# Will this change to a Trainium2 kernel pass its check?

The kernel runs 3 model parts in a row (gemma1b, dsv2, olmo1) on the 8 cores of one Trainium2 chip. It is written with Tile and Bass and kept as a source tree under src/, which a build step joins into one file. The check builds it, runs it in the instruction-level simulator with the race detector on, and compares the outputs with a reference. The source before the change passes.

## The change

~~~diff
--- a/src/main.py
+++ b/src/main.py
@@ -25,7 +25,7 @@
     with tc.tile_critical(name="all", done=done):
         schedule.run(k)
         done.update(k.finished.done())
-    store = lambda out, in_: nc.sync.dma_start(out=out, in_=in_, cond=k.sp_pid == 0, max_dma_last_dim=2304)
+    store = lambda out, in_: nc.sync.dma_start(out=out, in_=in_, cond=k.sp_pid == 0, max_dma_last_dim=768)
     store(outs[0][0:128, :], k.sb["y0_rows0"][:])
     store(outs[0][128:256, 0:768], k.sb["y0_rows1"][:])
     store(outs[0][128:256, 768:1152], k.sb["y0_rows2"][:])
--- a/src/olmo1/attend.py
+++ b/src/olmo1/attend.py
@@ -1,6 +1,6 @@
 from src.common.kit import ACT, ALU, F32
-from src.common.ops import act_copy, activate, copy, mm, rowmax, ts, tt, turn
-from src.olmo1.config import BY_DVE, GROUPS, PAIRS, SCALE, slot
+from src.common.ops import activate, copy, mm, rowmax, ts, tt, turn
+from src.olmo1.config import PAIRS, SCALE, slot
 def scores(k, first, last, bank):
     k.pe.wait(k.m["o_q"], k.m["o_kT"], k.banks.free[bank] if first == 0 else None)
     for pair in range(first, last):
@@ -31,28 +31,15 @@
     a = tt(dve, total[:], total[:], e_new[:], ALU.add)
     dve.wait(a)
     a = dve.done(k.nc.vector.reciprocal(total[:], total[:]))
-    dve.wait(a, k.m["o_mask"])
-    own = sb.tiny("o_own", [PAIRS, 8], F32)
-    a = k.m["o_own"] = tt(dve, own[:], sb["o_mask"][:], total[:].to_broadcast([PAIRS, 8]), ALU.mult)
-    spread = sb["o_pb"][:].rearrange("p (i s q) -> p i s q", i=8, s=8)
-    e = sb["o_e"][:].rearrange("p (q i) -> p i q", i=8)
-    k.act.wait(a)
-    for s in range(BY_DVE, 8):
-        k.m["o_p act"] = activate(k, spread[:, :, s, :], e, ACT.Copy, scale=own[:, s : s + 1])
     dve.wait(a)
-    k.m["o_p"] = tt(dve, spread[:, :, 0:BY_DVE, :], e.unsqueeze(2).to_broadcast([PAIRS, 8, BY_DVE, 16]),
-                    own[:, 0:BY_DVE].unsqueeze(1).unsqueeze(3).to_broadcast([PAIRS, 8, BY_DVE, 16]), ALU.mult)
+    k.m["o_p"] = ts(dve, sb["o_p"][:], sb["o_e"][:], total[:], ALU.mult)
     k.m["o_w_new"] = tt(dve, w[:], e_new[:], total[:], ALU.mult)
-def turn_probs(k, banks, new_bank):
+def turn_probs(k, bank, new_bank):
     sb = k.sb
-    for n, (bank, lane) in enumerate(zip(banks, (k.dve, k.act))):
-        k.pe.wait(k.m["o_p"], k.m["o_p act"], k.banks.free[bank])
-        for i in range(4):
-            src = sb["o_pb"][:, 128 * (4 * n + i) : 128 * (4 * n + i) + 128]
-            t = turn(k, k.banks.turn(bank, 128, PAIRS, PAIRS * i), src, k.c["ident"][0:PAIRS, 0:PAIRS], mark=i == 3)
-        lane.wait(t)
-        out, src = sb["o_pT"][:, 4 * n : 4 * n + 4, :].rearrange("p i c -> p (i c)"), k.banks.turn(bank, 128, 4 * PAIRS)
-        k.m["o_pT", n] = k.banks.free[bank] = act_copy(k, out, src) if n else copy(lane, out, src)
+    k.pe.wait(k.m["o_p"], k.banks.free[bank])
+    t = turn(k, k.banks.turn(bank, 128, PAIRS), sb["o_p"][:], k.c["ident"][0:PAIRS, 0:PAIRS], mark=True)
+    k.dve.wait(t)
+    k.m["o_pT"] = k.banks.free[bank] = copy(k.dve, sb["o_pT"][:], k.banks.turn(bank, 128, PAIRS))
     k.pe.wait(k.m["o_w_new"], k.banks.free[new_bank])
     w = k.banks.acc(new_bank, 128, PAIRS)
     t = mm(k, w, sb["o_w_new"][:].to_broadcast([PAIRS, 128]), sb["ident_f"][0:PAIRS, 0:PAIRS], True, True, mark=True)
@@ -60,13 +47,12 @@
     k.m["o_new v"] = k.banks.free[new_bank] = tt(k.dve, sb["o_qxk"][:], sb["o_vT"][:], w, ALU.mult)
 def mix(k, part, bank):
     sb, out = k.sb, k.banks.acc(bank, 128, PAIRS)
-    of_group = lambda a, g: a.rearrange("p (h b) -> p h b", h=2)[:, :, 4 * g : 4 * g + 4]
-    k.pe.wait(k.m["o_pT", 0], k.m["o_pT", 1], None if part else k.banks.free[bank])
-    for g in range(8, GROUPS) if part else range(8):
-        k.pe.wait(k.m["o_v", g // 2])
-        v = sb["o_v0"][:, 8 * g : 8 * g + 8, :] if g < 8 else sb[f"o_v{g // 2 - 3}"][:, 8 * (g % 2) : 8 * (g % 2) + 8, :]
-        for i in range(8):
-            t = mm(k, of_group(out, g), v[:, i, :], of_group(sb["o_pT"][:, i, :], g), i == 0, i == 7, mark=i == 7)
+    pairs = [pair for pair in range(PAIRS) if (slot(pair) >= 64) == bool(part)]
+    k.pe.wait(k.m["o_pT"], [k.m["o_v", i] for i in ((4, 5) if part else range(4))], None if part else k.banks.free[bank])
+    for pair in pairs:
+        s = slot(pair)
+        v = sb["o_v0"][:, s, :] if s < 64 else sb[f"o_v{s // 16 - 3}"][:, s % 16, :]
+        t = mm(k, out[:, pair : pair + 1], v, sb["o_pT"][:, pair : pair + 1], True, True, mark=pair == pairs[-1])
     if part:
         k.dve.wait(k.m["o_new v"], t)
         a = k.banks.free[bank] = tt(k.dve, sb["o_q"][:], out, sb["o_qxk"][:], ALU.add)
--- a/src/olmo1/config.py
+++ b/src/olmo1/config.py
@@ -1,6 +1,5 @@
 BATCH, D, PAIRS = 48, 2048, 96
 SCALE = 0.088388348
-GROUPS, BY_DVE = 12, 5
 def slot(pair):
     return 2 * (pair % 48) + pair // 48
 
--- a/src/olmo1/inputs.py
+++ b/src/olmo1/inputs.py
@@ -1,15 +1,16 @@
 from src.common.stream import tiles
-def _by_eights(cache, out, first, count):
-    rows = cache[first // 2 : first // 2 + 4 * count].rearrange("b h s e -> (b h s) e").rearrange("(g p i) e -> p g (i e)", p=128, i=8)
-    return out.rearrange("p (g i) e -> p g (i e)", g=count), rows
+def _slots(cache, first, count):
+    return cache[first // 2 : (first + count) // 2].rearrange("b h s e -> s (b h) e")
 def load_keys(k, n, after=()):
-    k.m["keys", n] = k.stream.load(*_by_eights(k.ins["olmo1_k_past"], k.sb["o_kT"][:, 32 * n : 32 * n + 32, :], 32 * n, 4), after)
+    rows = k.ins["olmo1_k_past"][16 * n : 16 * n + 16].rearrange("b h s e -> (b h s) e").rearrange("(g p i) e -> p g (i e)", p=128, i=8)
+    out = k.sb["o_kT"][:, 32 * n : 32 * n + 32, :].rearrange("p (g i) e -> p g (i e)", g=4)
+    k.m["keys", n] = k.stream.load(out, rows, after)
 def load_projection(k, i, after):
     w = k.ins[f"olmo1_w_{'qkv'[i]}"]
     k.m["o_w", i] = [k.stream.load(k.sb["o_w"][:, i, k0 : k0 + 8], tiles(w, k0, k0 + 8), after) for k0 in (0, 8)]
 def load_values(k, part, after=()):
     out = k.sb["o_v0"][:, 16 * part : 16 * part + 16, :] if part < 4 else k.sb[f"o_v{part - 3}"][:]
-    k.m["o_v", part] = k.stream.load(*_by_eights(k.ins["olmo1_v_past"], out, 16 * part, 2), after)
+    k.m["o_v", part] = k.stream.load(out, _slots(k.ins["olmo1_v_past"], 16 * part, 16), after)
 def load_wo(k, after):
     k.m["o_wo"] = k.stream.load(k.sb["o_wo"][:], tiles(k.ins["olmo1_w_o"], 0, 16), after)
 
--- a/src/olmo1/plan.py
+++ b/src/olmo1/plan.py
@@ -9,10 +9,9 @@
     row("D", 36864, ("o_v1", [128, 16, 128], BF))
     at = row("D", 46272, ("o_v2", [128, 16, 128], BF), ("o_wo", [128, 16, 256], BF))
     assert at == 58560
-    at = row("D", 40960, ("o_e", [96, 128], F32), ("o_qk", [128, 4, 48], BF),
+    at = row("D", 40960, ("o_e", [96, 128], F32), ("o_p", [96, 128], BF), ("o_pT", [128, 96], BF), ("o_qk", [128, 4, 48], BF),
              ("o_vT", [128, 96], F32), ("o_q", [128, 96], BF), ("o_qxk", [128, 96], F32))
     assert at <= 43712
-    at = row("D", 25632, ("o_cg", [128, 16, 48], BF), ("o_pb", [96, 1024], BF), ("o_pT", [128, 8, 96], BF))
-    assert at <= 31232
+    row("D", 25632, ("o_cg", [128, 16, 48], BF))
     row("D", 31232, ("o_s", [128, 96], F32))
 
--- a/src/olmo1/project.py
+++ b/src/olmo1/project.py
@@ -1,4 +1,4 @@
-from src.common.kit import ALU, BF, F32, X
+from src.common.kit import ALU, BF, F32
 from src.common.norms import column_sums, over_tiles, over_tokens, squares
 from src.common.ops import copy, mm, rsqrt, stt, ts, tt
 def prepare(k):
@@ -8,9 +8,6 @@
     a = ts(dve, temp[:], k.c["ident"], k.g["cos"], ALU.mult)
     dve.wait(a)
     k.m["o_rot"] = stt(dve, sb.tiny("o_rot", [128, 128], BF)[:], k.c["swap128"], k.g["sin"], temp[:], ALU.mult, ALU.add)
-    mask = sb.tiny("o_mask", [96, 8], F32)
-    by_slot = k.c["ident"][0:96, 0:96].rearrange("p (h m j) -> p j h m", h=2, j=4)
-    k.m["o_mask"] = dve.done(k.nc.vector.tensor_reduce(out=mask[:].rearrange("p (j h) -> p j h", h=2), in_=by_slot, axis=X, op=ALU.add))
     k.pool.wait(k.pool.last)
     k.m["ones_f"] = k.pool.done(k.nc.gpsimd.memset(sb.tiny("ones_f", [128, 1], F32)[:], 1.0))
 def send(k):
--- a/src/phases/last.py
+++ b/src/phases/last.py
@@ -56,21 +56,20 @@
     mlp.product(k, 1)
     act_tables.use(k, "exp")
     rows.rows(k, 0, 5)
-    k.finished.output(k.pool, "y1_0")
     project.center(k, 4)
     turn_keys(k, (6, 7), 10, 11, on_act=True)
     project.project(k, 5)
     project.token_scales(k, 4)
     down(1, 0, part=(0, 2))
     project.rotate(k, 4, 5)
-    for name in ("y0_0", "y0_1", "y0_2"):
+    for name in ("y0_0", "y0_1", "y0_2", "y1_0"):
         k.finished.output(k.sp, name)
     attend.scores(k, 0, 96, 4)
     attend.turn_scores(k, 4, 5, 6)
     attend.softmax(k, 5, 6)
     down(1, 0, part=(2, 4))
     down(1, 1, part=(0, 2))
-    attend.turn_probs(k, (5, 7), 6)
+    attend.turn_probs(k, 5, 6)
     attend.mix(k, 0, 4)
     attend.mix(k, 1, 4)
     down(1, 1, part=(2, 4))
~~~

## Review

The change rewrites the value load of olmo1, the softmax tail, the probability turn and the mix, drops o_pb and o_mask, and moves the y1_0 output to another queue. This look asks how main.py stores outputs and runs the schedule.

~~~text
$ cat -n src/main.py | sed -n '1,60p'
1	from src.common.kit import BF, Kit
2	from src.dsv2 import plan as dsv2_plan
3	from src.gemma1b import plan as gemma_plan
4	from src.olmo1 import plan as olmo1_plan
5	from src import schedule
6	ALL = ("core_a", "core_b", "hbm")
7	HEADS = ("core_a", "core_b")
8	def input_shard_spec():
9	    return {
10	        "gemma1b_w_q": (None, HEADS), "gemma1b_w_o": (HEADS, None), "gemma1b_w_gate": (None, ALL), "gemma1b_w_up": (None, ALL), "gemma1b_w_down": (ALL, None),
11	        "dsv2_w_q": (None, ALL), "dsv2_w_lift": (None, ALL), "dsv2_w_o": (None, ALL), "dsv2_g_m": (ALL,),
12	        "dsv2_w_gate": (None, ALL), "dsv2_w_up": (None, ALL), "dsv2_w_down": (ALL, None),
13	        "olmo1_w_q": (None, ALL), "olmo1_w_k": (None, ALL), "olmo1_w_v": (None, ALL), "olmo1_w_o": (None, ALL),
14	        "olmo1_k_past": (None, ALL, None, None), "olmo1_v_past": (None, ALL, None, None),
15	    }
16	def tile_stack_gemma1b_dsv2_olmo1_kernel(tc, ins, outs):
17	    nc = tc.nc
18	    k = Kit(tc, ins, outs)
19	    gemma_plan.place(k)
20	    dsv2_plan.place(k)
21	    olmo1_plan.place(k)
22	    shapes = {"y0_2": [8, 16, 1152], "y1_0": [128, 8, 256], "y1_1a": [128, 8, 128], "y1_1b": [128, 8, 128], "y2": [48, 8, 256]}
23	    rows = k.rows = {name: nc.dram_tensor(f"rows_{name}", shape, BF, addr_space="Shared") for name, shape in shapes.items()}
24	    done = {}
25	    with tc.tile_critical(name="all", done=done):
26	        schedule.run(k)
27	        done.update(k.finished.done())
28	    store = lambda out, in_: nc.sync.dma_start(out=out, in_=in_, cond=k.sp_pid == 0, max_dma_last_dim=2304)
29	    store(outs[0][0:128, :], k.sb["y0_rows0"][:])
30	    store(outs[0][128:256, 0:768], k.sb["y0_rows1"][:])
31	    store(outs[0][128:256, 768:1152], k.sb["y0_rows2"][:])
32	    store(outs[0][256:384, :], rows["y0_2"].rearrange("r i d -> (r i) d"))
33	    store(outs[1][0:128, :], rows["y1_0"].rearrange("p r c -> p (r c)"))
34	    halves = outs[1][128:256, :].rearrange("p (r i c) -> p i r c", r=8, i=2)
35	    store(halves[:, 0], rows["y1_1a"][:, :, :])
36	    store(outs[2][:, :], rows["y2"].rearrange("p r c -> p (r c)"))
37	    store(halves[:, 1], rows["y1_1b"][:, :, :])
~~~

The run sits in one tile_critical block whose done dictionary comes from k.finished, and the stores follow on nc.sync with max_dma_last_dim=2304. This look asks how last.py orders the phase the change edits.

~~~text
$ cat -n src/phases/last.py | sed -n '1,80p'
1	from src.common import act_tables
2	from src.dsv2 import mlp, out, rows
3	from src.gemma1b import finish
4	from src.olmo1 import attend, inputs, project
5	from src.olmo1 import out as o_out
6	from src.phases.keys import turn_keys
7	from src.phases.mlp import UP
8	def dsv2_mlp_and_olmo1(k):
9	    up = lambda g, j: mlp.up_tile(k, g, j, UP[j % 2])
10	    def down(g, *quads, banks=(0, 1, 2, 3), part=(0, 4)):
11	        for n in quads:
12	            mlp.down(k, g, n // 2, n % 2, banks[n], n % 2 == 1 or g == 1 and n == 0, *part)
13	    def first_tile(g, bank):
14	        ready = mlp.up_products(k, g, 0, UP[0])
15	        out.end_scales(k, g, bank)
16	        mlp.up_scale(k, g, 0, UP[0], ready)
17	    act_tables.use(k, "silu")
18	    out.start_scales(k, 0)
19	    first_tile(0, 5)
20	    for n in range(3):
21	        inputs.load_keys(k, n, k.m["up done", 2])
22	    for j in range(1, 5):
23	        up(0, j)
24	    out.w_o(k, 1, 4)
25	    out.residual(k, 1, 4)
26	    up(0, 5)
27	    out.send(k, 1, 5)
28	    for i in range(3):
29	        inputs.load_projection(k, i, [k.m["rows", "y0_0"], k.m["rows", "y0_1"], k.m["down 1", 2]])
30	    for part in (0, 1):
31	        inputs.load_values(k, part, [k.m["query", 1, 1], k.m["kn", 1, 1], k.m["d_v", 1]])
32	    for part in (2, 3):
33	        inputs.load_values(k, part, k.m["d_out", 1])
34	    mlp.silu(k, 0)
35	    mlp.product(k, 0)
36	    project.prepare(k)
37	    finish.turn_rows(k, 2, (6, 7))
38	    turn_keys(k, (4, 5), 0, 1, on_act=True)
39	    down(0, 0, 1, 2, 3, banks=(6, 7, 4, 5))
40	    for part in (4, 5):
41	        inputs.load_values(k, part, k.m["y0 read"])
42	    inputs.load_wo(k, k.m["d_mix", 1].read)
43	    turn_keys(k, (4, 5), 2, 3)
44	    out.start_scales(k, 1)
45	    turn_keys(k, (7, 4), 4, 5, on_act=True)
46	    first_tile(1, 6)
47	    up(1, 1), up(1, 2)
48	    turn_keys(k, (5,), 6)
49	    mlp.finish(k, 0, 7)
50	    project.send(k)
51	    up(1, 3)
52	    turn_keys(k, (4, 5), 7)
53	    up(1, 4), up(1, 5)
54	    mlp.silu(k, 1)
55	    turn_keys(k, (4, 5), 8, 9)
56	    mlp.product(k, 1)
57	    act_tables.use(k, "exp")
58	    rows.rows(k, 0, 5)
59	    k.finished.output(k.pool, "y1_0")
60	    project.center(k, 4)
61	    turn_keys(k, (6, 7), 10, 11, on_act=True)
62	    project.project(k, 5)
63	    project.token_scales(k, 4)
64	    down(1, 0, part=(0, 2))
65	    project.rotate(k, 4, 5)
66	    for name in ("y0_0", "y0_1", "y0_2"):
67	        k.finished.output(k.sp, name)
68	    attend.scores(k, 0, 96, 4)
69	    attend.turn_scores(k, 4, 5, 6)
70	    attend.softmax(k, 5, 6)
71	    down(1, 0, part=(2, 4))
72	    down(1, 1, part=(0, 2))
73	    attend.turn_probs(k, (5, 7), 6)
74	    attend.mix(k, 0, 4)
75	    attend.mix(k, 1, 4)
76	    down(1, 1, part=(2, 4))
77	    down(1, 2, 3)
78	    mlp.finish(k, 1, 6, (0,))
79	    rows.rows(k, 1, 5, (0,))
80	    o_out.w_o(k, 4)
~~~

The store code and the order in last.py up to line 80 are known. This look asks where finished, its output method and its done method are defined and used across src.

~~~text
$ grep -rnE 'finished|class Finished|def output|max_dma_last_dim' src
src/main.py:27:        done.update(k.finished.done())
src/main.py:28:    store = lambda out, in_: nc.sync.dma_start(out=out, in_=in_, cond=k.sp_pid == 0, max_dma_last_dim=2304)
src/phases/last.py:59:    k.finished.output(k.pool, "y1_0")
src/phases/last.py:67:        k.finished.output(k.sp, name)
src/schedule.py:9:        k.finished.output(k.act, name)
src/schedule.py:11:    k.finished.end()
src/common/finished.py:1:class Finished:
src/common/finished.py:3:        self.k, self.sem = k, k.tc.alloc_semaphore("finished")
src/common/finished.py:6:    def output(self, lane, name):
src/common/kit.py:5:from src.common.finished import Finished
src/common/kit.py:27:        self.finished = Finished(self)
src/common/stream.py:15:        sp.eng.dma_start(out=out, in_=in_, **({"max_dma_last_dim": run} if run else {})).then_inc(self.ring[slot], 16)
~~~

The last.py lines show the load triggers and bank order; finished lives in src/common/finished.py and is also used at schedule.py line 9. This look asks what output, end and done wait for and increment.

~~~text
$ cat -n src/common/finished.py | sed -n '1,60p'
1	class Finished:
2	    def __init__(self, k):
3	        self.k, self.sem = k, k.tc.alloc_semaphore("finished")
4	        self.lanes = (k.pe, k.act, k.dve, k.pool, k.sp)
5	        self.landed = {}
6	    def output(self, lane, name):
7	        sem = self.landed[name] = self.k.tc.alloc_semaphore(f"landed_{name}")
8	        lane.wait(self.k.m["rows", name])
9	        lane.eng.nop().then_inc(sem, 1)
10	    def end(self):
11	        for lane in self.lanes:
12	            lane.eng.nop().then_inc(self.sem, 1)
13	    def done(self):
14	        k = self.k
15	        inside = {"y0_0": ["y0_rows0"], "y0_1": ["y0_rows1", "y0_rows2"]}
16	        names = {n: sorted(set().union(*map(k.sb.sharing, inside[n]))) for n in inside}
17	        rows = {n: [k.sb[s][:] for s in names[n]] if n in names else [k.rows[n][:]] for n in self.landed}
18	        rest = [k.sb[n][:] for n in sorted(k.sb.used.difference(*names.values()))] + [b[:] for b in k.banks.f32]
19	        return {(sem, 1): rows[n] for n, sem in self.landed.items()} | {(self.sem, len(self.lanes)): rest}
~~~

This look asks how attend.py before the change computes scores, softmax, probabilities and mix.

~~~text
$ cat -n src/olmo1/attend.py | sed -n '1,80p'
1	from src.common.kit import ACT, ALU, F32
2	from src.common.ops import act_copy, activate, copy, mm, rowmax, ts, tt, turn
3	from src.olmo1.config import BY_DVE, GROUPS, PAIRS, SCALE, slot
4	def scores(k, first, last, bank):
5	    k.pe.wait(k.m["o_q"], k.m["o_kT"], k.banks.free[bank] if first == 0 else None)
6	    for pair in range(first, last):
7	        k.m["o_S"] = mm(k, k.banks.acc(bank, 128, 1, pair), k.sb["o_kT"][:, slot(pair), :], k.sb["o_q"][:, pair : pair + 1], True, True, mark=pair == last - 1)
8	def turn_scores(k, s_bank, bank, new_bank):
9	    sb = k.sb
10	    k.dve.wait(k.m["o_S"])
11	    a = k.banks.free[s_bank] = copy(k.dve, sb["o_s"][:], k.banks.acc(s_bank, 128, PAIRS))
12	    k.pe.wait(k.m["o_qxk"], k.m["ones_f"], k.banks.free[new_bank])
13	    k.m["o_new"] = mm(k, k.banks.acc(new_bank, PAIRS, 1), sb["o_qxk"][:], sb["ones_f"][:], True, True, mark=True)
14	    k.pe.wait(a, k.m["ident_f"], k.banks.free[bank])
15	    k.m["o_s"] = turn(k, k.banks.acc(bank, PAIRS, 128), sb["o_s"][:], sb["ident_f"][:], mark=True)
16	def softmax(k, bank, new_bank):
17	    sb, dve = k.sb, k.dve
18	    s, new = k.banks.acc(bank, PAIRS, 128), k.banks.acc(new_bank, PAIRS, 1)
19	    top, e_new, total, w = (sb.tiny(f"o_{n}", [PAIRS, 1], F32) for n in ("top", "e_new", "total", "w_new"))
20	    dve.wait(k.m["o_s"], k.m["o_new"])
21	    a = rowmax(k, top[:], s)
22	    dve.wait(a)
23	    a = tt(dve, top[:], top[:], new, ALU.max)
24	    dve.wait(a)
25	    a = ts(dve, top[:], top[:], -SCALE, ALU.mult)
26	    k.act.wait(a)
27	    activate(k, sb["o_e"][:], s, ACT.Exp, scale=SCALE, bias=top[:], accum=total[:])
28	    a = activate(k, e_new[:], new, ACT.Exp, scale=SCALE, bias=top[:])
29	    k.banks.free[bank] = k.banks.free[new_bank] = a
30	    dve.wait(a)
31	    a = tt(dve, total[:], total[:], e_new[:], ALU.add)
32	    dve.wait(a)
33	    a = dve.done(k.nc.vector.reciprocal(total[:], total[:]))
34	    dve.wait(a, k.m["o_mask"])
35	    own = sb.tiny("o_own", [PAIRS, 8], F32)
36	    a = k.m["o_own"] = tt(dve, own[:], sb["o_mask"][:], total[:].to_broadcast([PAIRS, 8]), ALU.mult)
37	    spread = sb["o_pb"][:].rearrange("p (i s q) -> p i s q", i=8, s=8)
38	    e = sb["o_e"][:].rearrange("p (q i) -> p i q", i=8)
39	    k.act.wait(a)
40	    for s in range(BY_DVE, 8):
41	        k.m["o_p act"] = activate(k, spread[:, :, s, :], e, ACT.Copy, scale=own[:, s : s + 1])
42	    dve.wait(a)
43	    k.m["o_p"] = tt(dve, spread[:, :, 0:BY_DVE, :], e.unsqueeze(2).to_broadcast([PAIRS, 8, BY_DVE, 16]),
44	                    own[:, 0:BY_DVE].unsqueeze(1).unsqueeze(3).to_broadcast([PAIRS, 8, BY_DVE, 16]), ALU.mult)
45	    k.m["o_w_new"] = tt(dve, w[:], e_new[:], total[:], ALU.mult)
46	def turn_probs(k, banks, new_bank):
47	    sb = k.sb
48	    for n, (bank, lane) in enumerate(zip(banks, (k.dve, k.act))):
49	        k.pe.wait(k.m["o_p"], k.m["o_p act"], k.banks.free[bank])
50	        for i in range(4):
51	            src = sb["o_pb"][:, 128 * (4 * n + i) : 128 * (4 * n + i) + 128]
52	            t = turn(k, k.banks.turn(bank, 128, PAIRS, PAIRS * i), src, k.c["ident"][0:PAIRS, 0:PAIRS], mark=i == 3)
53	        lane.wait(t)
54	        out, src = sb["o_pT"][:, 4 * n : 4 * n + 4, :].rearrange("p i c -> p (i c)"), k.banks.turn(bank, 128, 4 * PAIRS)
55	        k.m["o_pT", n] = k.banks.free[bank] = act_copy(k, out, src) if n else copy(lane, out, src)
56	    k.pe.wait(k.m["o_w_new"], k.banks.free[new_bank])
57	    w = k.banks.acc(new_bank, 128, PAIRS)
58	    t = mm(k, w, sb["o_w_new"][:].to_broadcast([PAIRS, 128]), sb["ident_f"][0:PAIRS, 0:PAIRS], True, True, mark=True)
59	    k.dve.wait(t, k.m["o_vT"], k.m["o_qxk"])
60	    k.m["o_new v"] = k.banks.free[new_bank] = tt(k.dve, sb["o_qxk"][:], sb["o_vT"][:], w, ALU.mult)
61	def mix(k, part, bank):
62	    sb, out = k.sb, k.banks.acc(bank, 128, PAIRS)
63	    of_group = lambda a, g: a.rearrange("p (h b) -> p h b", h=2)[:, :, 4 * g : 4 * g + 4]
64	    k.pe.wait(k.m["o_pT", 0], k.m["o_pT", 1], None if part else k.banks.free[bank])
65	    for g in range(8, GROUPS) if part else range(8):
66	        k.pe.wait(k.m["o_v", g // 2])
67	        v = sb["o_v0"][:, 8 * g : 8 * g + 8, :] if g < 8 else sb[f"o_v{g // 2 - 3}"][:, 8 * (g % 2) : 8 * (g % 2) + 8, :]
68	        for i in range(8):
69	            t = mm(k, of_group(out, g), v[:, i, :], of_group(sb["o_pT"][:, i, :], g), i == 0, i == 7, mark=i == 7)
70	    if part:
71	        k.dve.wait(k.m["o_new v"], t)
72	        a = k.banks.free[bank] = tt(k.dve, sb["o_q"][:], out, sb["o_qxk"][:], ALU.add)
73	        k.m["o_mix"] = k.exchange.gather(sb["o_mix"][:].rearrange("p r h b -> p r (h b)"), sb["o_q"][:], "R p f -> S p R f", after=[a])
~~~

The output of y1_0 waits for the mark named rows y1_0, and that wait moves from pool to sp. This look asks how the exchange sets its marks and which engines it uses.

~~~text
$ cat -n src/common/exchange.py | sed -n '1,80p'
1	from concourse import mybir
2	from src.common.lanes import Mark
3	F32 = mybir.dt.float32
4	class Exchange:
5	    def __init__(self, k):
6	        self.k, self.sends = k, 0
7	        self.all_read = []
8	    def _send(self, after, out, in_, **word):
9	        pool = self.k.pool
10	        pool.wait(after)
11	        n, self.sends = self.sends, self.sends + 1
12	        arrived, read = self.k.tc.alloc_semaphore(f"arrived{n}"), self.k.tc.alloc_semaphore(f"read{n}")
13	        trigger = pool.eng.remote_dma_broadcast_einops(out, in_, remote_sem=arrived, local_sem=read, **word)
14	        mark = Mark(arrived, trigger.ins.remote_sem_inc())
15	        mark.read = Mark(read, pool.eng.remote_dma_broadcast_local_sem_inc)
16	        mark.ready = after
17	        self.all_read.append(mark.read)
18	        return mark
19	    def prime(self):
20	        sb = self.k.sb
21	        if "prime_src" not in sb.tensors:
22	            self.k.m["prime_src"] = self.k.pool.done(self.k.nc.gpsimd.memset(sb.tiny("prime_src", [128, 2], F32)[:], 0.0))
23	        landing = sb.tiny(f"prime{self.sends}", [128, 8, 2], F32)
24	        self.all_read.append(self.gather(landing[:], sb["prime_src"][:], "R p c -> S p R c", after=[self.k.m["prime_src"]]))
25	    def gather(self, out, in_, word=None, after=()):
26	        return self._send(after, out, in_, repeat=word or "R p f -> S R p f")
27	    def scatter(self, out, in_, word, after=()):
28	        return self._send(after, out, in_, rearrange=word)
~~~

The scores in attend.py have natural position order only if the turn of the keys restores it. This look asks what turn_keys calls in src/phases/keys.py.

~~~text
$ grep -rnE . src/phases/keys.py
1:from src.olmo1 import keys
2:def turn_keys(k, banks, *parts, on_act=False):
3:    for i, n in enumerate(parts):
4:        keys.turn_part(k, n, banks[i % len(banks)], on_act or i % 2 == 1)
~~~

The new row at D 40960 ends at 43264 by the shapes: 512 for o_e, 256 for o_p, 192 for o_pT, 384 for o_qk, 384 for o_vT, 192 for o_q, 384 for o_qxk. This look asks which gemma1b tiles reach D 40960 to 43264.

~~~text
$ cat -n src/gemma1b/plan.py | sed -n '1,50p'
1	from src.common.kit import BF, F32
2	from src.gemma1b.config import EACH, FF, GROUPS, KT, OWN, PAD
3	BLOCK = 8704
4	def place(k):
5	    row = k.sb.row
6	    row("A", 0, ("x_tok", [128, 3, 1152], BF), ("xT", [128, 9, 384], BF), ("w_k", [128, 9, 256], BF), ("w_v", [128, 9, 256], BF),
7	        ("w_q", [128, 9, 256], BF), ("w_o", [128, 2, 1152], BF),
8	        *((f"w_{way}{a}", [128 - 64 * a, 1152], BF) for way in ("src", "dst") for a in (0, 1)))
9	    row("B", 0, ("w_gate", [128, KT * FF + PAD], BF), ("w_up", [128, KT * FF + PAD], BF), ("w_down", [128, 7, 1152], BF))
10	    row("B", 24576, *((f"y0_side{g}", [128, KT, 128], BF) for g in (0, 1)))
11	    row("D", 43712, ("y0_rows0", [128, 1152], BF))
12	    row("D", 58560, ("y0_rows1", [128, 768], BF))
13	    row("D", 59840, ("pairs", [128, 64], BF), ("pairs8", [64, 32], BF))
14	    k.sb.tiny("y0_rows2", [128, 384], BF)
15	    row("C", 22656, ("junk", [128, 3, 1152], BF), ("x48", [48, 1152], BF))
16	    at = row("D", 0, ("mask", [128, 2, 384], BF), ("cos", [128, 3, 128], BF), ("sin", [128, 3, 128], BF), ("head_gains", [1, 512], BF),
17	             ("ck", [128, 3, 256], F32), ("sk", [128, 3, 256], F32), ("cq", [128, 2, 256], F32), ("sq", [128, 2, 256], F32),
18	             ("kT", [128, 2, 384], BF), ("qT", [128, 2, 192], BF), ("v", [128, 3, 256], BF), ("t1", [128, 2, 256], F32),
19	             ("t2", [128, 2, 256], F32), ("kr", [128, 3, 256], BF), ("prob", [128, 2, 384], F32), ("probn", [128, 2, 384], BF),
20	             ("probT", [128, 3, 192], BF))
21	    at = row("D", at, ("mixT", [128, 2, 192], BF), ("cos_q", [128, 2, 128], BF), ("sin_q", [128, 2, 128], BF))
22	    assert at <= 32768
23	    at = row("D", 32768, ("xo", [128, KT, OWN], BF), ("x1", [128, KT, OWN], F32), ("nsq", [128, KT, OWN], BF), ("yg", [128, KT, OWN], F32))
24	    for g in range(GROUPS):
25	        at = row("D", at, (f"h_src{g}", [128, KT, EACH], BF), (f"yr_src{g}", [128, KT + 2, EACH], BF))
26	    at = row("D", at, ("y0_tok", [16, 1152], BF))
27	    assert at <= 43712
28	    for g in range(GROUPS):
29	        row("D", BLOCK * g + 4096, (f"y_src{g}", [128, 1152], BF), (f"y_dst{g}", [128, 1152], BF))
30	    row("D", BLOCK * 2, ("hT2", [128, 8, KT, EACH], BF), ("hid2", [128, 7, 128], BF), ("gate2", [128, 7, 128], BF))
31	    at = row("D", 43712, *((f"hT{g}", [128, 8, KT, EACH], BF) for g in (0, 1)), *((f"hid{g}", [128, 7, 128], BF) for g in (0, 1)),
32	             ("act1", [128, 2, 128], BF))
33	    assert at <= 58304
~~~

The grep on keys.py showed that turn_keys calls keys.turn_part of src/olmo1/keys.py, so the order of scores was not shown. This look asks which order of positions the turned keys have.

~~~text
$ cat -n src/olmo1/keys.py | sed -n '1,40p'
1	from src.common.ops import act_copy, copy, turn
2	def turn_part(k, n, bank, on_act):
3	    keys = k.sb["o_kT"][:, 8 * n : 8 * n + 8, :]
4	    k.pe.wait(k.m["keys", n // 4], k.banks.free[bank])
5	    for i in range(8):
6	        t = turn(k, k.banks.turn(bank, 128, 128, 128 * i), keys[:, i, :], k.c["ident"], mark=i == 7)
7	    out, src = keys.rearrange("p s (q i) -> p s q i", i=8), k.banks.turn(bank, 128, 1024).rearrange("p (i s q) -> p s q i", i=8, s=8)
8	    lane = k.act if on_act else k.dve
9	    lane.wait(t)
10	    e = k.banks.free[bank] = act_copy(k, out, src) if on_act else copy(k.dve, out, src)
11	    k.m.setdefault("o_kT", []).append(e)
~~~

The exchange sends from pool and gives arrived marks. The pool wait at last.py line 59 stood ahead of later pool sends. This look asks for the sends in src.

~~~text
$ grep -rnE 'exchange\.|EACH =|EACH, |OWN =|OWN, |PAD = |KT, |KT = |"y0 read"|stream\.load|k\.pool|gpsimd|y1T|y1_first' src
src/olmo1/inputs.py:6:    k.m["keys", n] = k.stream.load(*_by_eights(k.ins["olmo1_k_past"], k.sb["o_kT"][:, 32 * n : 32 * n + 32, :], 32 * n, 4), after)
src/olmo1/inputs.py:9:    k.m["o_w", i] = [k.stream.load(k.sb["o_w"][:, i, k0 : k0 + 8], tiles(w, k0, k0 + 8), after) for k0 in (0, 8)]
src/olmo1/inputs.py:12:    k.m["o_v", part] = k.stream.load(*_by_eights(k.ins["olmo1_v_past"], out, 16 * part, 2), after)
src/olmo1/inputs.py:14:    k.m["o_wo"] = k.stream.load(k.sb["o_wo"][:], tiles(k.ins["olmo1_w_o"], 0, 16), after)
src/olmo1/project.py:14:    k.pool.wait(k.pool.last)
src/olmo1/project.py:15:    k.m["ones_f"] = k.pool.done(k.nc.gpsimd.memset(sb.tiny("ones_f", [128, 1], F32)[:], 1.0))
src/olmo1/project.py:17:    k.m["y1T"] = k.exchange.gather(k.sb["y1T"][:].rearrange("p r m t -> p r (m t)"), k.sb["y1_first"][:].rearrange("p m t -> p (m t)"), "R p f -> S p R f",
src/olmo1/project.py:20:    sb, y = k.sb, k.sb["y1T"][:].rearrange("p r m t -> p (r m) t")
src/olmo1/project.py:21:    mean, t = column_sums(k, bank, [y[:, j, :] for j in range(16)], sb["over2048"][:], [k.m["y1T"], k.m["over2048"]])
src/olmo1/project.py:22:    k.dve.wait(k.m["y1T"], t)
src/olmo1/project.py:49:    dve.wait(k.m["o_qkv"], k.m["o_scale"], k.m["y0 read"])
src/olmo1/plan.py:7:    row("A", 44160, ("y1T", [128, 8, 2, 48], BF))
src/olmo1/plan.py:8:    row("D", 46016, ("y1_first", [128, 2, 48], BF))
src/olmo1/attend.py:73:        k.m["o_mix"] = k.exchange.gather(sb["o_mix"][:].rearrange("p r h b -> p r (h b)"), sb["o_q"][:], "R p f -> S p R f", after=[a])
src/olmo1/out.py:19:    k.m["rows", "y2"] = k.exchange.gather(k.rows["y2"][:, :, :], tok[:], "R p c -> S p R c", after=[a])
src/gemma1b/config.py:2:KT = 9
src/gemma1b/config.py:3:OWN = 48
src/gemma1b/config.py:8:PAD = 128 * 7 - FF
src/gemma1b/config.py:10:GROUPS, EACH = 3, 16
src/gemma1b/inputs.py:5:from src.gemma1b.config import FF, GROUPS, HIDDEN, KT, PAD, PARTS, WINDOW
src/gemma1b/inputs.py:19:    k.m["x"].append(k.stream.load(k.sb["x_tok"][:, 2, :], k.ins["gemma1b_x"][256:384, :]))
src/gemma1b/inputs.py:27:    k.m[name] = k.stream.load(*_by_row(k, name), after)
src/gemma1b/inputs.py:35:    k.m["x48"] = [k.stream.load(x48[16 * g : 16 * g + 16, :], x[bass.ds(k.sp_pid * 16 + 128 * g, 16), :]) for g in range(GROUPS)]
src/gemma1b/inputs.py:37:    k.m["w_o"] = k.stream.load(k.sb["w_o"][:], tiles(k.ins["gemma1b_w_o"], 0, 2))
src/gemma1b/inputs.py:41:    k.m.setdefault((name, part), []).append(k.stream.load(out, tiles(k.ins[f"gemma1b_{name}"], k0, k1)[:, :, c0:c1], after))
src/gemma1b/inputs.py:45:        k.m.setdefault("w_down", []).append(k.stream.load(k.sb["w_down"][:, k0:full, :], tiles(down, k0, full), after))
src/gemma1b/inputs.py:47:        k.m.setdefault("w_down", []).append(k.stream.load(k.sb["w_down"][0:n, 6, :], down[768:864, :], after))
src/gemma1b/inputs.py:50:        k.m["pad"] = k.pool.done(k.nc.gpsimd.memset(k.sb[name][:, KT * FF : KT * FF + PAD], 0.0))
src/gemma1b/inputs.py:57:    c, own = Batch(k, k.pool, "gemma_own"), bass.ds(k.pool_pid % 2, 1)
src/gemma1b/inputs.py:64:    c, own, mask = Batch(k, k.pool, "gemma_mask"), bass.ds(k.pool_pid % 2, 1), inline(k, "gemma_mask", masks())
src/gemma1b/mlp.py:3:from src.gemma1b.config import EACH, FF, HIDDEN, KT
src/gemma1b/mlp.py:53:        k.m["y", g] = k.exchange.scatter(sb[f"y_dst{g}"][:], src[:], "R (S t) c -> S (R t) c", after=[k.m["y part", g, i] for i in range(3)])
src/gemma1b/turn_x.py:4:from src.gemma1b.config import EPS, KT, OWN
src/gemma1b/turn_x.py:73:        t = turn(k, k.banks.turn(bank, 128, OWN, OWN * kt), k.sb["x48"][:, 128 * kt : 128 * kt + 128], k.c["ident"][0:48, 0:48], mark=kt == KT - 1)
src/gemma1b/plan.py:2:from src.gemma1b.config import EACH, FF, GROUPS, KT, OWN, PAD
src/gemma1b/plan.py:10:    row("B", 24576, *((f"y0_side{g}", [128, KT, 128], BF) for g in (0, 1)))
src/gemma1b/plan.py:23:    at = row("D", 32768, ("xo", [128, KT, OWN], BF), ("x1", [128, KT, OWN], F32), ("nsq", [128, KT, OWN], BF), ("yg", [128, KT, OWN], F32))
src/gemma1b/plan.py:25:        at = row("D", at, (f"h_src{g}", [128, KT, EACH], BF), (f"yr_src{g}", [128, KT + 2, EACH], BF))
src/gemma1b/plan.py:30:    row("D", BLOCK * 2, ("hT2", [128, 8, KT, EACH], BF), ("hid2", [128, 7, 128], BF), ("gate2", [128, 7, 128], BF))
src/gemma1b/plan.py:31:    at = row("D", 43712, *((f"hT{g}", [128, 8, KT, EACH], BF) for g in (0, 1)), *((f"hid{g}", [128, 7, 128], BF) for g in (0, 1)),
(99 lines in all)
~~~

The listing was cut off at 40 of 99 lines, so the list of sends is not complete. This look asks in src/dsv2/mlp.py what down and finish wait for, since sends follow the removed pool wait.

~~~text
$ cat -n src/dsv2/mlp.py | sed -n '1,80p'
1	from src.common.kit import ACT, ALU
2	from src.common.ops import act_copy, activate, copy, mm, tt
3	from src.dsv2.config import EACH, FF, GROUPS, HIDDEN
4	def _product(k, g, j, w, bank):
5	    h0 = HIDDEN[j][0]
6	    k.pe.wait(k.m["d_pad"], k.m[w], k.m["xg", g], k.banks.free[bank])
7	    for kt in range(16):
8	        t = mm(k, k.banks.acc(bank, 128, EACH), k.sb[w][:, FF * kt + h0 : FF * kt + h0 + 128], k.sb[f"xg{g}"][:, kt // 2, 128 * (kt % 2) : 128 * (kt % 2) + 128],
9	               kt == 0, kt == 15, mark=kt == 15)
10	    return t
11	def zero_rows(k):
12	    for g in range(GROUPS):
13	        for rows in (slice(32, 64), slice(64, 128)):
14	            k.pool.wait(k.pool.last)
15	            k.m["d_zeros"] = k.pool.done(k.nc.gpsimd.memset(k.sb[f"d_hid{g}"][rows, 5, :], 0.0))
16	def up_products(k, g, j, banks):
17	    return [_product(k, g, j, w, bank) for w, bank in zip(("d_gate", "d_up"), banks)]
18	def up_scale(k, g, j, banks, ready):
19	    sb, size = k.sb, HIDDEN[j][1]
20	    for t, bank, out in zip(ready, banks, (sb["d_a"], sb[f"d_hid{g}"])):
21	        k.dve.wait(t, k.m["r2", g], k.m.get(("d_hid", 0)) if g else None, k.m["d_zeros"])
22	        k.m["d_ab", g] = k.banks.free[bank] = tt(k.dve, out[0:size, j, :], k.banks.acc(bank, size, EACH), sb["r2"][0:size, EACH * g : EACH * g + EACH], ALU.mult)
23	def up_tile(k, g, j, banks):
24	    up_scale(k, g, j, banks, up_products(k, g, j, banks))
25	def _parts(j0, j1):
26	    return [(slice(0, 128), slice(j0, min(j1, 5)))] * (j0 < 5) + [(slice(0, HIDDEN[-1][1]), slice(5, 6))] * (j1 == 6)
27	def silu(k, g, j0=0, j1=6):
28	    k.act.wait(k.m["d_ab", g])
29	    for rows, tiles in _parts(j0, j1):
30	        a = k.sb["d_a"][rows, tiles, :]
31	        k.m["d_silu", g] = activate(k, a, a, ACT.Silu)
32	def product(k, g, j0=0, j1=6):
33	    k.dve.wait(k.m["d_silu", g])
34	    for rows, tiles in _parts(j0, j1):
35	        hid = k.sb[f"d_hid{g}"][rows, tiles, :]
36	        k.m["d_hid", g] = tt(k.dve, hid, k.sb["d_a"][rows, tiles, :], hid, ALU.mult)
37	def down(k, g, i, quad, bank, on_act, s0=0, s1=4):
38	    sb, src, dst = k.sb, k.sb[f"d_y_src{g}"], k.sb[f"d_y_dst{g}"]
39	    y = k.banks.acc(bank, 128, 4 * EACH).rearrange("p (s t) -> p s t", s=4)
40	    k.pe.wait(k.m["d_down"], k.m["d_hid", g], k.banks.free[bank] if s0 == 0 else None)
41	    for s in range(s0, s1):
42	        m = 2 * (4 * quad + s) + i
43	        for j in range(6):
44	            t = mm(k, y[:, s, :], sb["d_down"][:, j, 128 * m : 128 * m + 128], sb[f"d_hid{g}"][:, j, :], j == 0, j == 5, mark=j == 5)
45	    if s1 < 4:
46	        return
47	    lane = k.act if on_act else k.dve
48	    lane.wait(t)
49	    out = src[:, 4 * quad : 4 * quad + 4, i, :]
50	    e = k.banks.free[bank] = act_copy(k, out, y) if on_act else copy(k.dve, out, y)
51	    k.m["d_y part", g, i, quad] = e
52	    if quad and g:
53	        k.m["d_y", g, i] = k.exchange.scatter(dst[:, :, i, :], src[:, :, i, :], "R p S t -> S p R t", after=[k.m["d_y part", g, i, 0], e])
54	    elif quad and i:
55	        parts = [k.m["d_y part", g, a, b] for a in (0, 1) for b in (0, 1)]
56	        k.m["d_y", g, 0] = k.m["d_y", g, 1] = k.exchange.scatter(dst[:], src[:], "R p S i t -> S p R i t", after=[*parts, k.m["d_mix", 1]])
57	def finish(k, g, bank, tiles=(0, 1)):
58	    sb, count = k.sb, len(tiles)
59	    y, tile_ = k.banks.acc(bank, 128, count * EACH), slice(tiles[0], tiles[-1] + 1)
60	    k.pe.wait([k.m["d_y", g, i] for i in tiles], k.banks.free[bank])
61	    for r in range(8):
62	        t = mm(k, y, k.c["ident"], sb[f"d_y_dst{g}"][:, r, tile_, :], r == 0, r == 7, mark=r == 7)
63	    k.dve.wait(t)
64	    cols, y = slice(EACH * g, EACH * g + EACH), y.rearrange("p (i t) -> p i t", i=count)
65	    if g == 0:
66	        k.m["y1 first"] = tt(k.dve, sb["y1_first"][:], y[:, :, 0:48], sb["x2"][:, :, 0:48], ALU.add)
67	    e = k.banks.free[bank] = tt(k.dve, sb["y1b"][:, tile_, cols], y, sb["x2"][:, tile_, cols], ALU.add)
68	    for i in tiles:
69	        k.m["y1b", g, i] = e
~~~

Sends after line 59 follow PE work behind mlp.finish, which waits for the d_y arrivals. The D places are computed from KT 9, OWN 48, EACH 16: y0_tok spans 39872 to 42176 and crosses the new o_p, o_pT and o_qk. This look asks what project.py waits for before it writes o_qk, o_vT, o_q and o_qxk.

~~~text
$ cat -n src/olmo1/project.py | sed -n '1,80p'
1	from src.common.kit import ALU, BF, F32, X
2	from src.common.norms import column_sums, over_tiles, over_tokens, squares
3	from src.common.ops import copy, mm, rsqrt, stt, ts, tt
4	def prepare(k):
5	    sb, dve = k.sb, k.dve
6	    temp = sb.tiny("o_rot_t", [128, 128], F32)
7	    dve.wait(k.m["tables"], k.m["gains"])
8	    a = ts(dve, temp[:], k.c["ident"], k.g["cos"], ALU.mult)
9	    dve.wait(a)
10	    k.m["o_rot"] = stt(dve, sb.tiny("o_rot", [128, 128], BF)[:], k.c["swap128"], k.g["sin"], temp[:], ALU.mult, ALU.add)
11	    mask = sb.tiny("o_mask", [96, 8], F32)
12	    by_slot = k.c["ident"][0:96, 0:96].rearrange("p (h m j) -> p j h m", h=2, j=4)
13	    k.m["o_mask"] = dve.done(k.nc.vector.tensor_reduce(out=mask[:].rearrange("p (j h) -> p j h", h=2), in_=by_slot, axis=X, op=ALU.add))
14	    k.pool.wait(k.pool.last)
15	    k.m["ones_f"] = k.pool.done(k.nc.gpsimd.memset(sb.tiny("ones_f", [128, 1], F32)[:], 1.0))
16	def send(k):
17	    k.m["y1T"] = k.exchange.gather(k.sb["y1T"][:].rearrange("p r m t -> p r (m t)"), k.sb["y1_first"][:].rearrange("p m t -> p (m t)"), "R p f -> S p R f",
18	                                     after=[k.m["y1 first"]])
19	def center(k, bank):
20	    sb, y = k.sb, k.sb["y1T"][:].rearrange("p r m t -> p (r m) t")
21	    mean, t = column_sums(k, bank, [y[:, j, :] for j in range(16)], sb["over2048"][:], [k.m["y1T"], k.m["over2048"]])
22	    k.dve.wait(k.m["y1T"], t)
23	    k.m["o_cg"], k.m["o_sq"] = [], []
24	    for i in (slice(0, 8), slice(8, 16)):
25	        c = k.banks.free[bank] = tt(k.dve, sb["o_c"][:, i, :], y[:, i, :], over_tiles(mean, 8), ALU.subtract)
26	        k.dve.wait(c)
27	        k.m["o_cg"].append(tt(k.dve, sb["o_cg"][:, i, :], sb["o_c"][:, i, :], over_tokens(k.g["o_a"][:, i], 48), ALU.mult))
28	        k.m["o_sq"].append(squares(k, sb["o_c"][:, i, :], c, sb["o_sq"][:, i, :]))
29	def project(k, bank):
30	    out = k.banks.acc(bank, 128, 288).rearrange("p (t b) -> p t b", t=6)
31	    k.pe.wait(k.banks.free[bank], k.m["eps"])
32	    mm(k, k.banks.acc(bank, 128, 288), k.sb["ones"][:], k.sb["zero"][:].to_broadcast([128, 288]), True, False)
33	    for piece in (0, 1):
34	        k.pe.wait(k.m["o_cg"][piece], [k.m["o_w", i][piece] for i in range(3)])
35	        for part in range(6):
36	            for j in range(8 * piece, 8 * piece + 8):
37	                t = mm(k, out[:, part, :], k.sb["o_w"][:, part // 2, j, 128 * (part % 2) : 128 * (part % 2) + 128], k.sb["o_cg"][:, j, :],
38	                       False, part == 5 and j == 15, mark=j == 15)
39	    k.m["o_qkv"] = t
40	def token_scales(k, bank):
41	    sb = k.sb
42	    scale = sb.tiny("o_scale", [128, 48], F32)
43	    var, t = column_sums(k, bank, [sb["o_sq"][:, j, :] for j in range(16)], sb["over2048"][:], k.m["o_sq"])
44	    k.act.wait(t)
45	    k.m["o_scale"] = k.banks.free[bank] = rsqrt(k, scale[:], scale[:], var, 1.0, sb["eps"][:])
46	def rotate(k, bank, qkv_bank):
47	    sb, dve = k.sb, k.dve
48	    qkv = k.banks.acc(qkv_bank, 128, 288).rearrange("p (t b) -> p t b", t=6)
49	    dve.wait(k.m["o_qkv"], k.m["o_scale"], k.m["y0 read"])
50	    a = tt(dve, sb["o_qk"][:], qkv[:, 0:4, :], over_tiles(sb["o_scale"][:], 4), ALU.mult)
51	    k.m["o_vT"] = k.banks.free[qkv_bank] = tt(dve, sb["o_vT"][:].rearrange("p (h b) -> p h b", h=2), qkv[:, 4:6, :], over_tiles(sb["o_scale"][:], 2), ALU.mult)
52	    k.pe.wait(a, k.m["o_rot"], k.banks.free[bank])
53	    rot = k.banks.acc(bank, 128, 192)
54	    t = mm(k, rot, sb["o_rot"][:], sb["o_qk"][:].rearrange("p a b -> p (a b)"), True, True, mark=True)
55	    dve.wait(t)
56	    k.m["o_q"] = copy(dve, sb["o_q"][:], rot[:, 0:96])
57	    dve.wait(k.m["o_q"])
58	    k.m["o_qxk"] = k.banks.free[bank] = tt(dve, sb["o_qxk"][:], sb["o_q"][:], rot[:, 96:192], ALU.mult)
~~~

Project.py line 49 waits for y0 read before o_qk. Does the check on the changed kernel agree with the memory places, mapping and waits?

## Verdict

1. The change loads values with positions on partitions, makes one o_p and o_pT, multiplies pair by pair, waits for y1_0 on sp and passes max_dma_last_dim=768 to the stores.
2. Order of values: keys.py lines 7 to 11 put turned keys back in position order 8q+i, so scores and o_p columns match the natural positions of the new values. slot(pair) = 2b+h matches (b h).
3. Memory: the row at D 40960 ends at 43264, below y0_rows0 at 43712. y0_tok spans 39872 to 42176. Project.py line 49 makes dve wait for "y0 read" before o_qk; o_e, o_p and o_pT come after scores from o_q.
4. Waits: o_p follows the Exp mark and the reciprocal. The PE waits for o_p and bank 5, then for o_pT and the o_v marks of its part. One PE mark at the end of part 1 covers earlier columns, as PE runs in order; each column of bank 4 starts and stops alone, as in scores.
5. The heaviest risk is the lost pool wait for y1_0 ahead of sends to d_y_dst1 and o_mix. mlp.py line 60, called for group 0 at last.py line 49, makes PE wait for the d_y arrivals of group 0 before that work, and peers sent these on pool after turn_rows(2). The order likely holds. In last.py no load follows on sp.
6. Store argument max_dma_last_dim=768: the library's exact rule was not read, so this stays open but light.

Forecast: passes.

## The check

~~~text
tile_stack_gemma1b_dsv2_olmo1.py: 47 modules, 1904 lines
Relative error of output 0 in the simulator: 5.175e-03
Relative error of output 1 in the simulator: 6.809e-03
Relative error of output 2 in the simulator: 7.753e-03
1 passed
~~~

## What the pass rests on

The check passed with relative errors of 5.175e-03, 6.809e-03 and 7.753e-03, so it agrees with the answer. The one guard of the new value loads in mix is the wait on the o_v marks; does the kernel fail once that list is gone from the wait?

In mix of src/olmo1/attend.py, PE waits for the o_v marks of its part before it reads o_v0, o_v1 and o_v2. The other marks in that wait, o_pT and the free mark of bank 4, come from the compute engines and say nothing of the value loads that sp starts. Without the o_v marks nothing seen orders the landing of a load with the matmul that reads it. The race detector should then report a data race on one of these value tiles, even if the bytes landed in time.

~~~diff
--- a/src/olmo1/attend.py
+++ b/src/olmo1/attend.py
@@ -48,7 +48,7 @@
 def mix(k, part, bank):
     sb, out = k.sb, k.banks.acc(bank, 128, PAIRS)
     pairs = [pair for pair in range(PAIRS) if (slot(pair) >= 64) == bool(part)]
-    k.pe.wait(k.m["o_pT"], [k.m["o_v", i] for i in ((4, 5) if part else range(4))], None if part else k.banks.free[bank])
+    k.pe.wait(k.m["o_pT"], None if part else k.banks.free[bank])
     for pair in pairs:
         s = slot(pair)
         v = sb["o_v0"][:, s, :] if s < 64 else sb[f"o_v{s // 16 - 3}"][:, s % 16, :]
~~~

The build should pass, and the simulator run should stop with a RaceCondition between a value load and a PE matmul that reads o_v0, at the matmul line of mix in src/olmo1/attend.py.

~~~text
tile_stack_gemma1b_dsv2_olmo1.py: 47 modules, 1904 lines
E   concourse.bass_interp.WorkerRaceCondition: Worker process crashed during simulation: 1 (exit code 1), 2 (exit code 1), 3 (exit code 1), 4 (exit code 1), 5 (exit code 1), 6 (exit code 1), 7 (exit code 1), 8 (exit code 1)
E   Worker 1 raised bass_rust.RaceCondition: Single-core race (core 0)
E   READ(timed_kernel/o_v0_220) without proper synchronization with prior op WRITE(timed_kernel/o_v0_220) that updates stream13 to 48, but this READ only waited on stream13 >= 32. The prior op is SDMA packets on HWDGE queue of SP (qSPDynamicHW) engines 0,1,2,3,4,5,6,7,8,9,10,11,12,13,14,15 (#45 on engine 0).
E   Prior Instruction I-2627 :  SP DMACopy wait:S[stream13]>=32 out=[dt.bfloat16@timed_kernel/o_v0_220_set:[[8192, 128], [128, 16], [1, 128]]] in=[dt.bfloat16@olmo1_v_past_set:[[128, 128], [16384, 16], [1, 128]]] queue=qSPDynamicHW mode=Copy oob_is_err=True cce_op=AluOpType.bypass single_packet=False ant_dge_precooked=True  update:S[stream13]+=16 layer=timed_kernel
E   Current Instruction I-3535 :  PE Matmult wait:S[lane_dve]>=273 out=[dt.float32@bank4_set:[[512, 128], [1, 1]]] in=[dt.bfloat16@timed_kernel/o_pT_231_set:[[96, 128], [1, 1]], dt.bfloat16@timed_kernel/o_v0_220_set:[[8192, 128], [1, 128]]] start_tensor_calc=True stop_tensor_calc=True tile_size=(128, 128) tile_position=(0, 0)  layer=timed_kernel
E   Prior WRITE AP: PhysicalAccessPattern(ap=[[8192, 128], [128, 16], [1, 128]], offset=0, dtype=dt.bfloat16, dynamic_ap_info=None, memref='timed_kernel/o_v0_220', memsetref='timed_kernel/o_v0_220_set', shape_register=None, bass_ap=None)
E   Current READ AP: PhysicalAccessPattern(ap=[[8192, 128], [1, 128]], offset=0, dtype=dt.bfloat16, dynamic_ap_info=None, memref='timed_kernel/o_v0_220', memsetref='timed_kernel/o_v0_220_set', shape_register=None, bass_ap=None)
E   Shadow view of prior WRITE:1599
E   Shadow view of current READ:1090
E   Prior Instruction Traceback:
E     File "test_sim_stack_gemma1b_dsv2_olmo1.py", line 1161, in test_tile_stack_gemma1b_dsv2_olmo1
E       _rtest()
E     File "test_sim_stack_gemma1b_dsv2_olmo1.py", line 867, in test_tile_stack_gemma1b_dsv2_olmo1
E       _ret = tile_stack_gemma1b_dsv2_olmo1_kernel(tc, ins, outs)
E     File "src/main.py:26, in tile_stack_gemma1b_dsv2_olmo1_kernel
E       schedule__run(k)
E     File "src/schedule.py:7, in schedule__run
E       phases_last__dsv2_mlp_and_olmo1(k)
E     File "src/phases/last.py:31, in phases_last__dsv2_mlp_and_olmo1
E       olmo1_inputs__load_values(k, part, [k.m["query", 1, 1], k.m["kn", 1, 1], k.m["d_v", 1]])
E     File "src/olmo1/inputs.py:13, in olmo1_inputs__load_values
E       k.m["o_v", part] = k.stream.load(out, olmo1_inputs___slots(k.ins["olmo1_v_past"], 16 * part, 16), after)
E     File "src/common/stream.py:15, in load
E       sp.eng.dma_start(out=out, in_=in_, **({"max_dma_last_dim": run} if run else {})).then_inc(self.ring[slot], 16)
E   Current Instruction Traceback:
E     File "test_sim_stack_gemma1b_dsv2_olmo1.py", line 1161, in test_tile_stack_gemma1b_dsv2_olmo1
E       _rtest()
E     File "test_sim_stack_gemma1b_dsv2_olmo1.py", line 867, in test_tile_stack_gemma1b_dsv2_olmo1
E       _ret = tile_stack_gemma1b_dsv2_olmo1_kernel(tc, ins, outs)
E     File "src/main.py:26, in tile_stack_gemma1b_dsv2_olmo1_kernel
E       schedule__run(k)
E     File "src/schedule.py:7, in schedule__run
E       phases_last__dsv2_mlp_and_olmo1(k)
E     File "src/phases/last.py:73, in phases_last__dsv2_mlp_and_olmo1
E       olmo1_attend__mix(k, 0, 4)
E     File "src/olmo1/attend.py:55, in olmo1_attend__mix
E       t = common_ops__mm(k, out[:, pair : pair + 1], v, sb["o_pT"][:, pair : pair + 1], True, True, mark=pair == pairs[-1])
E     File "src/common/ops.py:3, in common_ops__mm
E       inst = k.nc.tensor.matmul(out, lhsT=lhsT, rhs=rhs, start=start, stop=stop)
E   caused by RuntimeError: in instruction I-3535: OpDebugInfo(OpDebugInfoData { op_name: None, tensorizer_id: None, filename: Some("tile_stack_gemma1b_dsv2_olmo1.py"), lineno: Some(292), bass_funcname: Some("common_ops__mm"), kernel_name: Some("test_tile_stack_gemma1b_dsv2_olmo1:timed_kernel"), 
E   (The other workers' errors are in this exception's `raised`, and on stderr.)
1 failed
~~~

## Why

In the changed src/olmo1/attend.py, mix makes PE wait for the o_v marks of its part before its matmuls read o_v0, o_v1 or o_v2. The changed kernel passed. With those marks taken out of the wait, the run stopped in a RaceCondition: the PE matmul's read of o_v0 had waited only for stream13 >= 32, while the load on the SP queue raises stream13 to 48. The runs do not isolate the move of the y1_0 wait from pool to sp, the new places in zone D or max_dma_last_dim=768. In these kernels, mix held where PE waited for the o_v marks of the values before reading them, and raced on o_v0 where those marks were removed.

Read before the verdict: src/main.py:1-60, src/phases/last.py:1-80, src/common/finished.py:1-60, src/olmo1/attend.py:1-80, src/common/exchange.py:1-80, src/gemma1b/plan.py:1-50, src/olmo1/keys.py:1-40, src/dsv2/mlp.py:1-80, src/olmo1/project.py:1-80.
